# Will this change to a Trainium2 kernel pass its check?

The kernel runs 3 model parts in a row (internvit, dcn, santa) on the 8 cores of one Trainium2 chip. It is written with Tile and Bass and kept as a source tree under src/, which a build step joins into one file. The check builds it, runs it in the instruction-level simulator with the race detector on, and compares the outputs with a reference. The source before the change passes.

## The change

~~~diff
--- a/src/internvit/enter.py
+++ b/src/internvit/enter.py
@@ -8,6 +8,7 @@
     pp = k.arena.pp
     with k.flows.section("vit_attention") as f:
         k.stream.issue(f, "c0")
+        k.spid = k.nc.sync.partition_id()
         turn, proj = Turn(k, f, v), Project(k, f, v)
         vbank = [pp[2][:, i, :].rearrange("p (b c) -> p b c", b=4) for i in range(2)]
         turn.block(2)
@@ -26,17 +27,17 @@
         proj.inverses([pp[2][:, i, :] for i in range(2)], pp[0][:, 0, :])
         proj.close(1, 0, kbank)
         proj.close(0, 0, qbank)
+        f.pe.wait(proj.spreadable)
+        proj.values(0, vbank[0], xa, 0)
+        proj.values(0, vbank[0], xa, 1)
         f.pe.wait(proj.done[1, 0, 1])
         proj.heads(1, 1, kbank, xb)
         proj.close(1, 1, kbank)
         turned = k.late.turn(f, turn.out[7], pp[3][:, 1, :].bitcast(BF16))
-        f.pe.wait(proj.spreadable)
-        proj.values(0, vbank[0], xa, 0)
+        proj.values(1, vbank[1], xb, 0)
         att.max_unit(f, 0, 0, [proj.done[1, 0, 0], proj.done[0, 0, 0], proj.done[1, 1, 0], proj.columns])
-        proj.values(0, vbank[0], xa, 1)
+        proj.values(1, vbank[1], xb, 1)
         att.max_unit(f, 0, 1, [turned])
-        proj.values(1, vbank[1], xb, 0)
-        proj.values(1, vbank[1], xb, 1)
         att.max_unit(f, 0, 2)
         att.max_unit(f, 0, 3)
         f.pe.wait(proj.done[0, 0, 1])
--- a/src/internvit/ln1.py
+++ b/src/internvit/ln1.py
@@ -17,34 +17,41 @@
         f.load(f.act, k.sems.early, v.gb[:, i, :], ins[cfg.N + n].rearrange("(p j) -> p j", p=P))
     for b, n in enumerate("qkv"):
         e = f.load(f.act, k.sems.early, v.brow[0:1, b, :], ins[cfg.N + "b_" + n].rearrange("(o c) -> o c", o=1))
+    issued = f.act.tick(k.nc.scalar.copy(v.lnv[:], k.c.turn[:]))
     k.nc.scalar.preload_act_table_set(LOG_EXP)
     quarter(0)
     weights = [f.load(f.sp, k.sems.w[b], v.wraw[:, b], ins[cfg.N + "w_" + n].rearrange("(p j) c -> p j c", p=P)) for b, n in enumerate("qkv")]
     for mark in weights:
         f.finish(mark, v.wraw)
+    f.sp.wait(issued)
     for i in range(1, 4):
         quarter(i)
     f.finish(k.late.load(f, f.sp, k.sems.late), v.pk1)
-    k.spid = k.nc.sync.partition_id()
-    pairs = x[0:384, :].rearrange("(n t) c -> t n c", t=2)
-    for at, n, rows in ((0, 24, pairs[1]), (24, 24, pairs[0]), (48, 16, x[384:512, :]), (64, 64, x[512:1024, :])):
-        own = f.load(f.sp, k.sems.own[1], v.xo[at : at + n, :], rows[bass.ds(k.spid * n, n), :])
-    f.finish(own, v.xo)
     return xl, e, weights
+def own_rows(k, v):
+    pairs = k.ins[cfg.N + "x"][0:384, :].rearrange("(n t) c -> t n c", t=2)
+    x = k.ins[cfg.N + "x"]
+    with k.flows.section("vit_own") as f:
+        pid = k.nc.gpsimd.partition_id()
+        for at, n, rows in ((0, 24, pairs[1]), (24, 24, pairs[0]), (48, 16, x[384:512, :]), (64, 64, x[512:1024, :])):
+            own = f.load(f.pool, k.sems.own[1], v.xo[at : at + n, :], rows[bass.ds(pid * n, n), :])
+        f.finish(own, v.xo)
 def padding(k, v):
     with k.flows.section("vit_padding") as f:
         f.finish(f.dve.tick(k.nc.vector.memset(v.srall[:], 0.0)), v.srall)
-        f.finish(f.dve.tick(k.nc.vector.memset(v.lift[:], 0.0)), v.lift)
-def statistics(k, v, prepare):
+def statistics(k, v, rows_of_bias, scale_weights):
     nc, c, pp = k.nc, k.c, k.arena.pp
     with k.flows.section("vit_statistics") as f:
         xl, e, weights = start_loads(k, f, v)
         zeroed = f.dve.tick(nc.vector.memset(v.bsel[:], 0.0))
+        f.finish(f.dve.tick(nc.vector.memset(v.lift[:], 0.0)), v.lift)
         fixed_parts(k, f, v)
         warm(k, pp[1][:, 0, :], 16)
         turn = Turn(k, f, v)
         f.pe.wait(v.loaded[0])
         turn.block(0)
+        turn.block(1)
+        warm(k, pp[1][:, 0, :], 24)
         f.dve.wait(statistics_of(k, f, v.st6, v.xl, 2, xl))
         m = aggregate(k, f, [v.mr[:, 0:2]], [v.st6[:]])
         f.act.wait(m)
@@ -52,11 +59,11 @@
         f.act.wait(m)
         nc.scalar.activation(v.mr[:, 1:2], v.lnv[:], ACT.Exp, scale=0.5)
         m = f.act.tick(nc.scalar.activation(v.mr[:, 2:3], v.lnv[:], ACT.Exp, scale=-0.5))
-        turn.block(1)
         f.dve.wait(zeroed, e)
         nc.vector.tensor_copy(v.gain[:], v.gb[:, 0, :])
         bsel = f.dve.tick(nc.vector.tensor_copy(v.bsel[:, :, 3:6], v.gb[:, 1, :].unsqueeze(2).broadcast_to([P, cfg.KB, 3])))
         f.finish(bsel, v.bsel, v.gain, v.gb, v.brow)
+        rows_of_bias(f, bsel, *weights)
         f.dve.wait(m)
         m = f.dve.tick(nc.vector.tensor_copy(v.t9[:, :, 0], v.mr[:]))
         nc.vector.tensor_copy(v.t9[:, :, 2], v.mr[:])
@@ -69,7 +76,7 @@
         m = f.dve.tick(nc.vector.tensor_copy(v.sr[0:ROWS, :], out))
         f.finish(m, v.sr, v.mr, v.t9, v.lnv, v.xl, v.st6, c.eps6, pp[2])
         f.finish(t, c.ident, c.ones, pp[1])
-        prepare(f, bsel, *weights)
+        scale_weights(f, bsel, *weights)
         for b, pair in ((0, pp[0]), (1, pp[3])):
             f.finish(turn.out[b], v.xnT, pair)
 def fixed_parts(k, f, v):
--- a/src/internvit/qkv.py
+++ b/src/internvit/qkv.py
@@ -4,18 +4,22 @@
 from src.common.types import ACT, ALU, P
 def lift_rows(k):
     return k.arena.pp[2][0:ROWS, 1, 0:384]
-def prepare(k, f, v, bsel, *weights):
+def rows_of_bias(k, f, v, bsel, *weights):
     nc, c, out = k.nc, k.c, lift_rows(k)
     f.pe.wait(bsel, *weights)
     for j in range(cfg.KB):
         nc.tensor.matmul(out, v.bsel[:, j, :], v.wraw[:, :, j, :], start=j == 0, stop=False)
     m = f.pe.tick(nc.tensor.matmul(out, c.pos[0:1, :], v.brow[0:1, :, :], start=False, stop=False))
     f.finish(m, v.wraw, v.bsel, v.brow, c.pos, k.arena.pp[2])
+def scale_weights(k, f, v, bsel, *weights):
+    nc = k.nc
     f.act.wait(bsel, *weights)
     f.dve.wait(bsel, *weights)
-    for j in range(4):
-        a = nc.scalar.activation(v.ws[:, :, j, :], v.wraw[:, :, j, :], ACT.Identity, scale=v.gain[:, j : j + 1])
-        d = nc.vector.tensor_scalar(v.ws[:, :, 4 + j, :], v.wraw[:, :, 4 + j, :], v.gain[:, 4 + j : 5 + j], None, ALU.mult)
+    for j in range(cfg.KB):
+        if j < 2:
+            a = nc.scalar.activation(v.ws[:, :, j, :], v.wraw[:, :, j, :], ACT.Identity, scale=v.gain[:, j : j + 1])
+        else:
+            d = nc.vector.tensor_scalar(v.ws[:, :, j, :], v.wraw[:, :, j, :], v.gain[:, j : j + 1], None, ALU.mult)
     for m in (f.act.tick(a), f.dve.tick(d)):
         f.finish(m, v.ws, v.wraw, v.gain)
 class Project:
--- a/src/schedule.py
+++ b/src/schedule.py
@@ -1,4 +1,5 @@
 import concourse.bass as bass
+from src.common import consts
 from src.common.types import P
 from src.dcn import cross0, cross1, finish, weights
 from src.internvit import enter, half_b, ln1, qkv
@@ -15,13 +16,15 @@
     pp, tiles = k.arena.pp, arrivals(v, m, d, s)
     att = Attend(k, v, (pp[0], pp[3]), [pp[2][:, i, :] for i in range(2)], [pp[1][:, i, :] for i in range(2)])
     ln1.padding(k, v)
+    consts.make(k)
     with k.x.line(SEMS, [t[:] for t in tiles]) as line:
         internvit(k, line, v, m, d, s, att)
         dcn(k, line, m, d, s)
         tokens(k, line, m, d, s)
 def internvit(k, line, v, m, d, s, att):
-    ln1.statistics(k, v, lambda f, *ready: qkv.prepare(k, f, v, *ready))
+    ln1.statistics(k, v, lambda f, *ready: qkv.rows_of_bias(k, f, v, *ready), lambda f, *ready: qkv.scale_weights(k, f, v, *ready))
     line.gather((v.srall[0 : ln1.ROWS], v.sr[0 : ln1.ROWS], "R p c -> S p R c"))
+    ln1.own_rows(k, v)
     enter.run(k, v, att)
     enter.to_owners(line, v.mixa, v.gotA)
     line.settle()
--- a/src/setup.py
+++ b/src/setup.py
@@ -1,5 +1,4 @@
 from types import SimpleNamespace
-from src.common import consts
 from src.common.params import Pack
 from src.dcn import config as dcn
 from src.dcn import plan as dplan
@@ -13,7 +12,6 @@
     sem, ins = k.tc.alloc_semaphore, k.ins
     some = lambda name, n: [sem(f"{name}{i}") for i in range(n)]
     k.sems = SimpleNamespace(x=some("x", 4), own=some("own", 2), w=some("w", 3), early=sem("early"), late=sem("late"), tail=sem("tail"), rows=sem("rows"))
-    consts.make(k)
     k.stream.plan(vit.loads(ins) + dcn.loads(ins) + santa.loads(ins), SLOTS)
     place, over = k.arena.place, k.arena.over_slots
     v, m, d, s = place("vit", vplan.ENTER), place("mlp", vplan.MLP), place("dcn", dplan.PLACES), place("santa", splan.PLACES)
~~~

## Review

The change moves row loads from the sync engine to GpSimd and into another section, moves the sync engine's partition id to another section, and puts the constants and the bias rows at other places in the order. What does src/internvit/ln1.py hold before the change, in its load, padding and statistics parts?

~~~text
$ cat -n src/internvit/ln1.py | sed -n '1,80p'
1	import concourse.bass as bass
2	from src.internvit import config as cfg
3	from src.common.norm import aggregate
4	from src.common.norm import statistics as statistics_of
5	from src.common.pe import warm
6	from src.common.types import ACT, LOG_EXP, P
7	ROWS = 9
8	DVE_COPIES = (3, 5)
9	def start_loads(k, f, v):
10	    ins, x, v.loaded = k.ins, k.ins[cfg.N + "x"], []
11	    def quarter(i):
12	        v.loaded.append(f.load(f.sp, k.sems.x[i], v.xs[i][:], x[256 * i : 256 * i + 256, :].rearrange("(p t) c -> p t c", t=2)))
13	        f.finish(v.loaded[i], v.xs[i])
14	    k.apid = k.nc.scalar.partition_id()
15	    xl = f.load(f.act, k.sems.own[0], v.xl[:], x[bass.ds(k.apid * P, P), :])
16	    for i, n in enumerate(("g_a", "b_a")):
17	        f.load(f.act, k.sems.early, v.gb[:, i, :], ins[cfg.N + n].rearrange("(p j) -> p j", p=P))
18	    for b, n in enumerate("qkv"):
19	        e = f.load(f.act, k.sems.early, v.brow[0:1, b, :], ins[cfg.N + "b_" + n].rearrange("(o c) -> o c", o=1))
20	    k.nc.scalar.preload_act_table_set(LOG_EXP)
21	    quarter(0)
22	    weights = [f.load(f.sp, k.sems.w[b], v.wraw[:, b], ins[cfg.N + "w_" + n].rearrange("(p j) c -> p j c", p=P)) for b, n in enumerate("qkv")]
23	    for mark in weights:
24	        f.finish(mark, v.wraw)
25	    for i in range(1, 4):
26	        quarter(i)
27	    f.finish(k.late.load(f, f.sp, k.sems.late), v.pk1)
28	    k.spid = k.nc.sync.partition_id()
29	    pairs = x[0:384, :].rearrange("(n t) c -> t n c", t=2)
30	    for at, n, rows in ((0, 24, pairs[1]), (24, 24, pairs[0]), (48, 16, x[384:512, :]), (64, 64, x[512:1024, :])):
31	        own = f.load(f.sp, k.sems.own[1], v.xo[at : at + n, :], rows[bass.ds(k.spid * n, n), :])
32	    f.finish(own, v.xo)
33	    return xl, e, weights
34	def padding(k, v):
35	    with k.flows.section("vit_padding") as f:
36	        f.finish(f.dve.tick(k.nc.vector.memset(v.srall[:], 0.0)), v.srall)
37	        f.finish(f.dve.tick(k.nc.vector.memset(v.lift[:], 0.0)), v.lift)
38	def statistics(k, v, prepare):
39	    nc, c, pp = k.nc, k.c, k.arena.pp
40	    with k.flows.section("vit_statistics") as f:
41	        xl, e, weights = start_loads(k, f, v)
42	        zeroed = f.dve.tick(nc.vector.memset(v.bsel[:], 0.0))
43	        fixed_parts(k, f, v)
44	        warm(k, pp[1][:, 0, :], 16)
45	        turn = Turn(k, f, v)
46	        f.pe.wait(v.loaded[0])
47	        turn.block(0)
48	        f.dve.wait(statistics_of(k, f, v.st6, v.xl, 2, xl))
49	        m = aggregate(k, f, [v.mr[:, 0:2]], [v.st6[:]])
50	        f.act.wait(m)
51	        m = f.act.tick(nc.scalar.activation(v.lnv[:], v.mr[:, 1:2], ACT.Ln, bias=c.eps6[:]))
52	        f.act.wait(m)
53	        nc.scalar.activation(v.mr[:, 1:2], v.lnv[:], ACT.Exp, scale=0.5)
54	        m = f.act.tick(nc.scalar.activation(v.mr[:, 2:3], v.lnv[:], ACT.Exp, scale=-0.5))
55	        turn.block(1)
56	        f.dve.wait(zeroed, e)
57	        nc.vector.tensor_copy(v.gain[:], v.gb[:, 0, :])
58	        bsel = f.dve.tick(nc.vector.tensor_copy(v.bsel[:, :, 3:6], v.gb[:, 1, :].unsqueeze(2).broadcast_to([P, cfg.KB, 3])))
59	        f.finish(bsel, v.bsel, v.gain, v.gb, v.brow)
60	        f.dve.wait(m)
61	        m = f.dve.tick(nc.vector.tensor_copy(v.t9[:, :, 0], v.mr[:]))
62	        nc.vector.tensor_copy(v.t9[:, :, 2], v.mr[:])
63	        f.dve.wait(m)
64	        m = f.dve.tick(nc.vector.tensor_sub(v.t9[:, :, 1], v.mr[:], v.t9[:, :, 0]))
65	        f.pe.wait(m)
66	        out = pp[2][0:ROWS, 0, 0:P]
67	        t = f.pe.tick(nc.tensor.matmul(out, v.t9[:].rearrange("p a b -> p (a b)"), c.ident[:], start=True, stop=True))
68	        f.dve.wait(t)
69	        m = f.dve.tick(nc.vector.tensor_copy(v.sr[0:ROWS, :], out))
70	        f.finish(m, v.sr, v.mr, v.t9, v.lnv, v.xl, v.st6, c.eps6, pp[2])
71	        f.finish(t, c.ident, c.ones, pp[1])
72	        prepare(f, bsel, *weights)
73	        for b, pair in ((0, pp[0]), (1, pp[3])):
74	            f.finish(turn.out[b], v.xnT, pair)
75	def fixed_parts(k, f, v):
76	    on_pool = ((v.va[:, 0, :, 64:128], 1.0, ()), (v.va[:, 1, :, 0:64], 1.0, (v.va,)), (v.mneg[:], 0.0, (v.mneg,)))
77	    on_dve = ((v.ka[64:128, :, :], 0.0, ()), (v.ka[64:65, :, :], 1.0, (v.ka,)), (v.qa[64:128, :, :], 0.0, (v.qa,)))
78	    for lane, parts in ((f.pool, on_pool), (f.dve, on_dve)):
79	        for part, value, tensors in parts:
80	            m = lane.tick(lane.eng.memset(part, value))
~~~

The lines show v.lift zeroed in the padding section, and v.lnv first written at line 51. What files does src/ hold, so that consts and flows can be found?

~~~text
$ wc -l src/*
    1 src/NAME
  206 src/build.py
   35 src/common/arena.py
   37 src/common/consts.py
   70 src/common/exchange.py
   50 src/common/flow.py
   17 src/common/kernel.py
   30 src/common/norm.py
   30 src/common/params.py
   18 src/common/pe.py
   29 src/common/stream.py
    9 src/common/types.py
    7 src/dcn/config.py
   76 src/dcn/cross0.py
   91 src/dcn/cross1.py
   61 src/dcn/finish.py
   12 src/dcn/parts.py
   45 src/dcn/plan.py
   16 src/dcn/rows.py
   22 src/dcn/weights.py
  103 src/internvit/attend.py
   17 src/internvit/config.py
   66 src/internvit/enter.py
   31 src/internvit/feed.py
   41 src/internvit/half_b.py
  102 src/internvit/ln1.py
   94 src/internvit/mlp.py
   53 src/internvit/norm2.py
   66 src/internvit/plan.py
   78 src/internvit/qkv.py
   23 src/main.py
   28 src/outputs.py
    8 src/santa/config.py
   33 src/santa/down.py
   49 src/santa/mlp.py
   29 src/santa/plan.py
   52 src/santa/up.py
   95 src/schedule.py
   35 src/setup.py
 1865 total
~~~

The listing names src/common/consts.py and src/common/flow.py; by the diff, v.lnv would gain a scalar copy out of k.c.turn in start_loads. Which engine writes each constant in src/common/consts.py, and which waits stand behind them?

~~~text
$ cat -n src/common/consts.py | sed -n '1,60p'
1	from src.common.arena import CONST_AT, CONST_BYTES
2	from src.common.types import ALU, BF16, F32, P
3	PLACES = {
4	    "identf": ([P], F32, 0),
5	    "ident": ([P], BF16, 512),
6	    "ones": ([P], BF16, 768),
7	    "eps6": ([1], F32, 1024),
8	    "eps5": ([1], F32, 1056),
9	    "neg": ([9], BF16, 1088),
10	    "pos": ([9], BF16, 1120),
11	    "invs": ([P], BF16, 1152),
12	    "inv": ([1], BF16, 1408),
13	    "rest": ([1], F32, 1440),
14	    "turn": ([1], F32, 1472),
15	}
16	def make(k):
17	    c, nc = k.arena.place("const", PLACES, CONST_AT, CONST_BYTES), k.nc
18	    k.c = c
19	    with k.flows.section("consts") as f:
20	        m = f.pool.tick(nc.gpsimd.memset(c.identf[:], 1.0))
21	        f.pool.wait(m)
22	        m = f.pool.tick(nc.gpsimd.affine_select(out=c.identf[:], in_=c.identf[:], compare_op=ALU.is_equal, fill=0.0, base=0, pattern=[[-1, P]], channel_multiplier=1))
23	        f.dve.wait(m)
24	        nc.vector.tensor_copy(c.ident[:], c.identf[:])
25	        nc.vector.memset(c.ones[:], 1.0)
26	        nc.vector.memset(c.eps6[:], 1e-6)
27	        nc.vector.memset(c.eps5[:], 1e-5)
28	        for t, at, value in ((c.neg, 0, -1.0), (c.pos, 3, 1.0)):
29	            m = f.dve.tick(nc.vector.memset(t[:], 0.0))
30	            f.dve.wait(m)
31	            nc.vector.memset(t[:, at : at + 3], value)
32	        nc.vector.tensor_add(c.invs[:], c.identf[:, 6:7].broadcast_to([P, P]), c.identf[:, 7:8].broadcast_to([P, P]))
33	        nc.vector.tensor_add(c.inv[:], c.identf[:, 6:7], c.identf[:, 7:8])
34	        m = f.dve.tick(nc.vector.tensor_add(c.rest[:], c.identf[:, 2:3], c.identf[:, 5:6]))
35	        f.dve.wait(m)
36	        f.dve.tick(nc.vector.tensor_scalar(c.turn[:], c.rest[:], -2.0, 1.0, ALU.mult, ALU.add))
37	        f.end(*(getattr(c, n) for n in PLACES), lanes=("dve",))
~~~

Lines 20 to 36 of consts.py put the constants on the pool and vector engines, with c.turn written last at line 36; line 37 ends the section with lanes dve. What do section, wait, tick, load, finish and end do in src/common/flow.py?

~~~text
$ cat -n src/common/flow.py | sed -n '1,50p'
1	from contextlib import contextmanager
2	ENGINES = ("pe", "act", "dve", "pool", "sp")
3	SETS = 3
4	class Lane:
5	    def __init__(self, eng, sem, section):
6	        self.eng, self.sem, self.section, self.n, self.seen = eng, sem, section, 0, {}
7	    def tick(self, ins):
8	        ins.then_inc(self.sem, 1)
9	        self.n += 1
10	        return (self.sem, self.n, self.section)
11	    def wait(self, *marks):
12	        for mark in marks:
13	            if mark is not None and mark[2] == self.section and self.seen.get(id(mark[0]), 0) < mark[1]:
14	                self.seen[id(mark[0])] = mark[1]
15	                self.eng.wait_ge(mark[0], mark[1])
16	class Flow:
17	    def __init__(self, done, lanes, section):
18	        self.done, self.lanes, self.section, self.loads = done, lanes, section, {}
19	        for name, lane in lanes.items():
20	            setattr(self, name, lane)
21	    def load(self, lane, sem, out, in_):
22	        lane.eng.dma_start(out=out, in_=in_).then_inc(sem, 16)
23	        self.loads[sem] = self.loads.get(sem, 0) + 16
24	        return (sem, self.loads[sem], self.section)
25	    def finish(self, mark, *tensors):
26	        self.done.setdefault(mark[:2], []).extend(t[:] for t in tensors)
27	    def end(self, *tensors, lanes=ENGINES):
28	        for name in lanes:
29	            if self.lanes[name].n:
30	                self.finish((self.lanes[name].sem, self.lanes[name].n), *tensors)
31	class Flows:
32	    def __init__(self, tc):
33	        nc = tc.nc
34	        self.tc, self.count = tc, 0
35	        self.engines = dict(pe=nc.tensor, act=nc.scalar, dve=nc.vector, pool=nc.gpsimd, sp=nc.sync)
36	        shared = dict(pool=tc.alloc_semaphore("pool"), sp=None)
37	        self.sems = [shared | {e: tc.alloc_semaphore(f"{e}{i}") for e in ENGINES[:3]} for i in range(SETS)]
38	    @contextmanager
39	    def section(self, name):
40	        sems = self.sems[self.count % SETS]
41	        self.count += 1
42	        done = {}
43	        flow = Flow(done, {e: Lane(self.engines[e], sems[e], self.count) for e in ENGINES}, self.count)
44	        with self.tc.tile_critical(name=name, done=done):
45	            yield flow
46	            for lane in flow.lanes.values():
47	                if lane.n:
48	                    done.setdefault((lane.sem, lane.n), [])
49	            for sem, n in flow.loads.items():
50	                done.setdefault((sem, n), [])
~~~

Flow.py shows three semaphore sets taken by section count (line 40), one pool semaphore shared by every set (line 36), no sync-engine semaphore, and waits ignoring marks of other sections (line 13). Which pages in docs describe tile_critical, its done argument and its boundary waits?

~~~text
$ grep -rnE 'tile_critical|done=' docs
(library or docs, not printed)
~~~

The grep in docs pointed to 02-tile.md lines 118 to 160, where critical sections and done= are described. Where do waits fall with done=?

~~~text
$ cat -n docs/trainium-docs/programming-models/02-tile.md | sed -n '116,176p'
(library or docs, not printed)
~~~

The page says that a tensor placed with alloc_sbuf_tensor_at and missing from done= keeps the drains, with a warning, that code behind the section which depends on what the body does with a listed tile waits for that tile's value, and that order among the instructions of a body is the kernel's. Among the hazards are the lnv overwrite without a wait, c.turn missing from done= and PSUM banks. What do Project and the lift code in src/internvit/qkv.py wait on?

~~~text
$ cat -n src/internvit/qkv.py | sed -n '1,78p'
1	from src.internvit import config as cfg
2	from src.internvit.ln1 import ROWS
3	from src.common.pe import accumulate
4	from src.common.types import ACT, ALU, P
5	def lift_rows(k):
6	    return k.arena.pp[2][0:ROWS, 1, 0:384]
7	def prepare(k, f, v, bsel, *weights):
8	    nc, c, out = k.nc, k.c, lift_rows(k)
9	    f.pe.wait(bsel, *weights)
10	    for j in range(cfg.KB):
11	        nc.tensor.matmul(out, v.bsel[:, j, :], v.wraw[:, :, j, :], start=j == 0, stop=False)
12	    m = f.pe.tick(nc.tensor.matmul(out, c.pos[0:1, :], v.brow[0:1, :, :], start=False, stop=False))
13	    f.finish(m, v.wraw, v.bsel, v.brow, c.pos, k.arena.pp[2])
14	    f.act.wait(bsel, *weights)
15	    f.dve.wait(bsel, *weights)
16	    for j in range(4):
17	        a = nc.scalar.activation(v.ws[:, :, j, :], v.wraw[:, :, j, :], ACT.Identity, scale=v.gain[:, j : j + 1])
18	        d = nc.vector.tensor_scalar(v.ws[:, :, 4 + j, :], v.wraw[:, :, 4 + j, :], v.gain[:, 4 + j : 5 + j], None, ALU.mult)
19	    for m in (f.act.tick(a), f.dve.tick(d)):
20	        f.finish(m, v.ws, v.wraw, v.gain)
21	class Project:
22	    def __init__(self, k, f, v):
23	        self.k, self.f, self.v, self.done = k, f, v, {}
24	        rows = v.srall[:].rearrange("p r c -> p (r c)")
25	        self.halves = [rows[:, cfg.HALF * h : cfg.HALF * (h + 1)].rearrange("p (n t) -> p t n", t=2) for h in range(2)]
26	    def rows(self, half, b):
27	        return self.halves[half][:, b // 2, P * (b % 2) : P * (b % 2) + P]
28	    def lift(self):
29	        f, v, nc, c, out = self.f, self.v, self.k.nc, self.k.c, lift_rows(self.k)
30	        for j in range(cfg.KB):
31	            ins = nc.tensor.matmul(out, c.neg[:], v.ws[:, :, j, :], start=False, stop=j == cfg.KB - 1)
32	        m = f.pe.tick(ins)
33	        f.dve.wait(m)
34	        nc.vector.tensor_copy(v.head[0:ROWS, :], out)
35	        m = f.dve.tick(nc.vector.tensor_scalar(v.tail[0:ROWS, :], out, c.rest[0:ROWS, :], None, ALU.mult))
36	        f.dve.wait(m)
37	        self.const = f.dve.tick(nc.vector.scalar_tensor_tensor(v.lift[0:ROWS, :], v.head[0:ROWS, :], c.turn[0:ROWS, :], v.tail[0:ROWS, :], ALU.mult, ALU.add))
38	    def inverses(self, banks, columns):
39	        f, v, nc, c = self.f, self.v, self.k.nc, self.k.c
40	        for half in range(2):
41	            m = f.pe.tick(nc.tensor.matmul(banks[half], c.invs[:], self.halves[half], start=True, stop=True))
42	            f.act.wait(m)
43	            self.spreadable = f.act.tick(nc.scalar.copy(v.rsb[:, half, :], banks[half]))
44	        for b in range(8):
45	            ins = nc.tensor.matmul(columns[:, b : b + 1], self.rows(b // 4, b % 4), c.inv[:], start=True, stop=True)
46	        m = f.pe.tick(ins)
47	        f.dve.wait(m)
48	        self.columns = f.dve.tick(nc.vector.tensor_copy(v.rscol[:], columns[:, 0:8]))
49	    def heads(self, i, half, bank, xt, blocks=range(cfg.KB)):
50	        f, v, nc = self.f, self.v, self.k.nc
51	        s = slice(half * cfg.HALF, (half + 1) * cfg.HALF)
52	        f.pe.wait(*xt)
53	        for j in blocks:
54	            nc.tensor.matmul(bank, v.ws[:, i, j, :], v.xnT[:, j, s], start=j == 0, stop=False)
55	    def close(self, i, half, bank):
56	        f, v, nc = self.f, self.v, self.k.nc
57	        s = slice(half * cfg.HALF, (half + 1) * cfg.HALF)
58	        f.pe.wait(self.const)
59	        m = f.pe.tick(nc.tensor.matmul(bank, v.lift[:, P * i : P * (i + 1)], self.halves[half], start=False, stop=True))
60	        f.dve.wait(m, self.spreadable)
61	        for h in range(cfg.HEADS):
62	            a = slice(64 * h, 64 * h + 64)
63	            ins = nc.vector.scalar_tensor_tensor((v.qa, v.ka)[i][0:64, h, s], bank[a, :], (cfg.SCALE, 1.0)[i], v.rsb[a, half, :], ALU.mult, ALU.mult)
64	            self.done[i, half, h] = f.dve.tick(ins)
65	    def values(self, half, bank, xt, part):
66	        f, v, nc = self.f, self.v, self.k.nc
67	        f.pe.wait(*xt, self.const)
68	        for b in (2 * part, 2 * part + 1):
69	            p = half * 4 + b
70	            terms = [(v.xnT[:, j, p * P : (p + 1) * P], v.ws[:, 2, j, :]) for j in range(cfg.KB)]
71	            ins = accumulate(self.k, bank[:, b, :], terms + [(self.rows(half, b), v.lift[:, 2 * P :])])
72	        m = f.pe.tick(ins)
73	        if part:
74	            f.dve.wait(m, self.columns)
75	            for h in range(cfg.HEADS):
76	                c = slice(64 * h, 64 * h + 64)
77	                ins = nc.vector.tensor_mul(v.va[:, h, 4 * half : 4 * half + 4, c], bank[:, :, c], v.rscol[:, 4 * half : 4 * half + 4].unsqueeze(2).broadcast_to([P, 4, 64]))
78	            self.done["v", half] = f.dve.tick(ins)
~~~

In qkv.py, values() waits on PE for xt and const and on DVE for columns, but not for spreadable. Which order in src/internvit/enter.py guards banks pp[2]?

~~~text
$ cat -n src/internvit/enter.py | sed -n '1,66p'
1	from src.internvit.ln1 import Turn
2	from src.internvit.qkv import Project
3	from src.common.pe import warm
4	from src.common.types import BF16
5	def to_owners(line, mix, got):
6	    line.swap((got, mix[:].rearrange("p (s q) -> p s q", s=8), "R p s q -> s p R q"))
7	def run(k, v, att):
8	    pp = k.arena.pp
9	    with k.flows.section("vit_attention") as f:
10	        k.stream.issue(f, "c0")
11	        turn, proj = Turn(k, f, v), Project(k, f, v)
12	        vbank = [pp[2][:, i, :].rearrange("p (b c) -> p b c", b=4) for i in range(2)]
13	        turn.block(2)
14	        turn.block(3)
15	        proj.lift()
16	        xa = [turn.out[i] for i in range(2, 4)]
17	        kbank, qbank = pp[1][:, 0, :], pp[1][:, 1, :]
18	        proj.heads(1, 0, kbank, xa)
19	        turn.block(4)
20	        turn.block(5)
21	        proj.heads(0, 0, qbank, xa)
22	        turn.block(6)
23	        turn.block(7)
24	        xb = [turn.out[i] for i in range(4, 8)]
25	        f.pe.wait(proj.const, turn.out[6])
26	        proj.inverses([pp[2][:, i, :] for i in range(2)], pp[0][:, 0, :])
27	        proj.close(1, 0, kbank)
28	        proj.close(0, 0, qbank)
29	        f.pe.wait(proj.done[1, 0, 1])
30	        proj.heads(1, 1, kbank, xb)
31	        proj.close(1, 1, kbank)
32	        turned = k.late.turn(f, turn.out[7], pp[3][:, 1, :].bitcast(BF16))
33	        f.pe.wait(proj.spreadable)
34	        proj.values(0, vbank[0], xa, 0)
35	        att.max_unit(f, 0, 0, [proj.done[1, 0, 0], proj.done[0, 0, 0], proj.done[1, 1, 0], proj.columns])
36	        proj.values(0, vbank[0], xa, 1)
37	        att.max_unit(f, 0, 1, [turned])
38	        proj.values(1, vbank[1], xb, 0)
39	        proj.values(1, vbank[1], xb, 1)
40	        att.max_unit(f, 0, 2)
41	        att.max_unit(f, 0, 3)
42	        f.pe.wait(proj.done[0, 0, 1])
43	        proj.heads(0, 1, qbank, xb, range(4))
44	        f.pe.wait(proj.done["v", 1], proj.done["v", 0])
45	        warm(k, pp[2][:, 1, :], 4)
46	        att.max_row(f, 0)
47	        proj.heads(0, 1, qbank, xb, range(4, 8))
48	        proj.close(0, 1, qbank)
49	        projected = att.projected(f)
50	        att.mixfree = [proj.done[1, 1, 1], proj.done[0, 1, 1]]
51	        att.stage(f, 0, True)
52	        att.stage(f, 1, True, v.mixa)
53	        att.stage(f, 2, True, v.mixa)
54	        k.stream.issue(f, "su0", att.mixfree[1])
55	        last = att.read[att.blocks - 1]
56	        f.finish(att.mixfree[1], v.mixa, v.rc)
57	        f.finish(att.exps[att.blocks - 1], pp[2])
58	        f.finish(att.row[3], v.qa, pp[0], pp[3])
59	        f.finish(last, pp[1], v.qa, v.ka, v.va, v.pT, k.c.ident)
60	        f.finish(projected, v.xnT)
61	        f.finish(att.read[0], v.srall, v.lift, k.c.invs, k.c.inv)
62	        f.finish(proj.done[0, 1, 1], v.rsb)
63	        f.finish(proj.done["v", 1], v.rscol)
64	        f.finish(proj.const, v.head, v.tail, k.c.rest, k.c.turn)
65	        f.finish(turned, v.cols1, v.cols1b)
66	        f.finish(att.rowed, v.mneg, v.ws, v.pk1, k.c.ones, k.c.neg)
~~~

The enter.py order matters together with the banks that max_unit touches, and these lines hold some of its calls and the marks passed to them. Which PSUM banks and semaphore marks do the units in src/internvit/attend.py write, read and wait on?

~~~text
$ cat -n src/internvit/attend.py | sed -n '1,70p'
1	from src.internvit import config as cfg
2	from src.common.types import ACT, ALU, AX, P
3	STAGES = [(0, 0), (0, 1), (1, 0), (1, 1)]
4	RING = 4
5	UNITS_AT = (0, 1, 3, 4)
6	class Attend:
7	    def __init__(self, k, v, maxbufs, scorebanks, mixbanks):
8	        self.k, self.v, self.maxbufs, self.scorebanks, self.mixbanks = k, v, maxbufs, scorebanks, mixbanks
9	        self.units, self.free = 0, [None, None]
10	        self.exps, self.summed = {}, {}
11	        self.blocks, self.read = 0, {}
12	        self.row, self.mixfree, self.rcfree = {}, [None, None], None
13	    def max_unit(self, f, s, qb, after=()):
14	        half, h = STAGES[s]
15	        v, nc = self.v, self.k.nc
16	        u = self.units % 2
17	        buf, q = self.maxbufs[u], half * cfg.HALF + qb * P
18	        f.pe.wait(self.free[u], *after)
19	        for j in range(2):
20	            ins = nc.tensor.matmul(buf[:, j, :], v.qa[:, h, q : q + P], v.ka[:, h, 512 * j : 512 * j + 512], start=True, stop=True)
21	        m = f.pe.tick(ins)
22	        f.dve.wait(m)
23	        self.free[u] = f.dve.tick(nc.vector.tensor_reduce(v.mneg[:, s % 2, qb, 64:65], buf[:], AX.XY, ALU.max, negate=True))
24	        self.units += 1
25	    def projected(self, f):
26	        return (f.pe.sem, f.pe.n, f.pe.section)
27	    def max_row(self, f, s):
28	        half, h = STAGES[s]
29	        v, nc = self.v, self.k.nc
30	        u = self.units % 2
31	        buf = self.maxbufs[u][:, 0, :]
32	        f.pe.wait(self.free[u], self.free[1 - u])
33	        for qb in range(4):
34	            ins = nc.tensor.matmul(buf[0:72, qb * P : (qb + 1) * P], v.mneg[:, s % 2, qb, :], self.k.c.ident[:], start=True, stop=True)
35	        m = self.rowed = f.pe.tick(ins)
36	        f.dve.wait(m)
37	        self.free[u] = self.row[s] = f.dve.tick(nc.vector.tensor_copy(v.qa[64:65, h, half * cfg.HALF : (half + 1) * cfg.HALF], buf[64:65, 0:512]))
38	        self.units += 1
39	    def score(self, f, s, kb):
40	        half, h = STAGES[s]
41	        v, nc = self.v, self.k.nc
42	        n = self.blocks
43	        f.pe.wait(self.row[s], self.exps.get(n - 2))
44	        bank = self.scorebanks[n % 2]
45	        m = f.pe.tick(nc.tensor.matmul(bank, v.ka[:, h, kb * P : (kb + 1) * P], v.qa[:, h, half * cfg.HALF : (half + 1) * cfg.HALF], start=True, stop=True))
46	        f.act.wait(m, self.read.get(n - RING))
47	        self.exps[n] = f.act.tick(nc.scalar.activation(v.pT[:, n % RING, :], bank, ACT.Exp))
48	        self.blocks += 1
49	    def mix(self, f, s, kb):
50	        h = STAGES[s][1]
51	        v, nc = self.v, self.k.nc
52	        n = self.blocks - 1 - (self.last - kb)
53	        f.pe.wait(self.exps[n], self.mixfree[s % 2] if kb == 0 else None)
54	        self.read[n] = f.pe.tick(nc.tensor.matmul(self.mixbanks[s % 2], v.va[:, h, kb, :], v.pT[:, n % RING, :], start=kb == 0, stop=kb == 7))
55	    def invert(self, f, s, step):
56	        h = STAGES[s][1]
57	        v, nc = self.v, self.k.nc
58	        a, z = slice(64 * h, 64 * h + 64), slice(64 - 64 * h, P - 64 * h)
59	        rc = v.rc[a, :]
60	        if step == 0:
61	            f.act.wait(self.summed[s])
62	            self.log = f.act.tick(nc.scalar.activation(rc, self.mixbanks[s % 2][z, :], ACT.Ln))
63	        else:
64	            f.act.wait(self.log)
65	            self.inverse = f.act.tick(nc.scalar.activation(rc, rc, ACT.Exp, scale=-1.0))
66	    def divide(self, f, s, out):
67	        h = STAGES[s][1]
68	        v, nc = self.v, self.k.nc
69	        a = slice(64 * h, 64 * h + 64)
70	        f.dve.wait(self.inverse, self.summed[s])
~~~

In enter.py every moved values() call stays behind proj.spreadable or the same waits, and the max_unit banks are pp[0] and pp[3] by schedule.py of the diff, so values banks in pp[2] gain no new user there. The lnv overwrite on the scalar engine without a wait needs a rule for two writes of one engine. What do docs say about same-engine order, write after write and the race detector?

~~~text
$ grep -rnE '[Ss]ame engine|same-engine|race detector|write-after-write|WAW|in program order' docs
(library or docs, not printed)
~~~

The grep pointed to 02-vector-engine.md line 325 for unwaited same-engine pairs. Does the vector page say whether a later write on the same engine over an earlier write needs a wait?

~~~text
$ cat -n docs/trainium-docs/engines/02-vector-engine.md | sed -n '318,334p'
(library or docs, not printed)
~~~

Vector page line 325 warns about a read after a write on one engine; the lnv pair is a write over a write, so it stays open. Where does src/ zero memory and then write it again on one engine, and which of those places hold a wait between?

~~~text
$ grep -rnE 'memset|zeroed|cleared|\.wait\(m\)$' src
src/internvit/attend.py:22:        f.dve.wait(m)
src/internvit/attend.py:36:        f.dve.wait(m)
src/internvit/qkv.py:33:        f.dve.wait(m)
src/internvit/qkv.py:36:        f.dve.wait(m)
src/internvit/qkv.py:42:            f.act.wait(m)
src/internvit/qkv.py:47:        f.dve.wait(m)
src/internvit/ln1.py:36:        f.finish(f.dve.tick(k.nc.vector.memset(v.srall[:], 0.0)), v.srall)
src/internvit/ln1.py:37:        f.finish(f.dve.tick(k.nc.vector.memset(v.lift[:], 0.0)), v.lift)
src/internvit/ln1.py:42:        zeroed = f.dve.tick(nc.vector.memset(v.bsel[:], 0.0))
src/internvit/ln1.py:50:        f.act.wait(m)
src/internvit/ln1.py:52:        f.act.wait(m)
src/internvit/ln1.py:56:        f.dve.wait(zeroed, e)
src/internvit/ln1.py:60:        f.dve.wait(m)
src/internvit/ln1.py:63:        f.dve.wait(m)
src/internvit/ln1.py:65:        f.pe.wait(m)
src/internvit/ln1.py:80:            m = lane.tick(lane.eng.memset(part, value))
src/internvit/ln1.py:81:            lane.wait(m)
src/dcn/rows.py:12:    f.dve.wait(m)
src/dcn/finish.py:10:    f.dve.wait(m)
src/dcn/finish.py:42:            f.pe.wait(m)
src/dcn/finish.py:44:            f.dve.wait(m)
src/dcn/weights.py:21:    f.dve.wait(m)
src/common/params.py:19:        f.dve.wait(m)
src/common/norm.py:17:    f.act.wait(m)
src/common/consts.py:20:        m = f.pool.tick(nc.gpsimd.memset(c.identf[:], 1.0))
src/common/consts.py:21:        f.pool.wait(m)
src/common/consts.py:23:        f.dve.wait(m)
src/common/consts.py:25:        nc.vector.memset(c.ones[:], 1.0)
src/common/consts.py:26:        nc.vector.memset(c.eps6[:], 1e-6)
src/common/consts.py:27:        nc.vector.memset(c.eps5[:], 1e-5)
src/common/consts.py:29:            m = f.dve.tick(nc.vector.memset(t[:], 0.0))
src/common/consts.py:30:            f.dve.wait(m)
src/common/consts.py:31:            nc.vector.memset(t[:, at : at + 3], value)
src/common/consts.py:35:        f.dve.wait(m)
src/santa/up.py:24:        f.dve.wait(m)
src/santa/up.py:26:        f.act.wait(m)
~~~

Lines of src/ put a wait between a memset and a second write on the same engine at consts.py 29 to 31, at ln1.py 42 to 58 and in the loop at ln1.py 80 to 81, while lnv gets none in the diff. The unwaited lnv overwrite and c.turn outside done= are still open. How does the check judge the changed kernel?

## Verdict

1. The change adds a scalar copy of c.turn into v.lnv, moves bias rows, turn.block(1) and values() earlier, moves consts.make out of setup to behind the padding, and loads v.xo from GpSimd.
2. PSUM: values() uses pp[2] behind proj.spreadable, set after both copies in inverses(); max_unit uses pp[0] and pp[3] (schedule.py 16). Bias rows use pp[2] bank 1, the statistics product bank 0. Closed.
3. v.lift: its memset still is listed in done= before vit_attention, so Tile orders the later write. Closed.
4. c.turn is read in vit_statistics but listed under no key there. By the Tile page that keeps drains with a warning, likely only slower.
5. v.lnv: the copy ticks the scalar semaphore and the sync engine waits for it. The Ln activation at ln1.py 51 writes the same bytes after waiting for the vector aggregate, which does not follow from that tick. Between two instructions of one body Tile puts no wait. Comparable double writes carry one (consts.py 29 to 31, ln1.py 42 and 56). No line read states the detector's rule for two writes of one engine, so this stays open; it weighs most and likely is reported as a data race.

Forecast: data race.

## The check

~~~text
tile_stack_internvit_dcn_santa.py: 37 modules, 1710 lines
E   concourse.bass_interp.WorkerRaceCondition: Worker process crashed during simulation: 1 (exit code 1), 2 (exit code 1), 3 (exit code 1), 4 (exit code 1), 5 (exit code 1), 6 (exit code 1), 7 (exit code 1), 8 (exit code 1)
E   Worker 1 raised bass_rust.RaceCondition: Single-core race (core 0)
E   WRITE(timed_kernel/vit_lnv_142) without proper synchronization with prior op WRITE(timed_kernel/vit_lnv_142) which is Activation instruction #7, but this WRITE is only synchronized with Activation instructions through #0.
E   Prior Instruction I-315 : ACT TensorCopy wait:S[DMAHOSTGEN0_88]>=16 out=[dt.float32@timed_kernel/vit_lnv_142_set:[[1, 128], [1, 1]]] in=[dt.float32@timed_kernel/const_turn_278_set:[[1, 128], [1, 1]]]  update:S[act2]++1 layer=timed_kernel
E   Current Instruction I-413 : ACT Activation wait:S[dve2]>=7 out=[dt.float32@timed_kernel/vit_lnv_142_set:[[1, 128], [1, 1]]] in=[dt.float32@timed_kernel/vit_mr_151_set+1:[[3, 128], [1, 1]], dt.float32@timed_kernel/const_eps6_271_set:[[1, 128], [1, 1]], 1, 0] func=ActivationFunctionType.Ln  update:S[act2]++1 layer=timed_kernel
E   Prior WRITE AP: PhysicalAccessPattern(ap=[[1, 128], [1, 1]], offset=0, dtype=dt.float32, dynamic_ap_info=None, memref='timed_kernel/vit_lnv_142', memsetref='timed_kernel/vit_lnv_142_set', shape_register=None, bass_ap=None)
E   Current WRITE AP: PhysicalAccessPattern(ap=[[1, 128], [1, 1]], offset=0, dtype=dt.float32, dynamic_ap_info=None, memref='timed_kernel/vit_lnv_142', memsetref='timed_kernel/vit_lnv_142_set', shape_register=None, bass_ap=None)
E   Shadow view of prior WRITE:78
E   Shadow view of current WRITE:78
E   Prior Instruction Traceback:
E     File "test_sim_stack_internvit_dcn_santa.py", line 1161, in test_tile_stack_internvit_dcn_santa
E       _rtest()
E     File "test_sim_stack_internvit_dcn_santa.py", line 867, in test_tile_stack_internvit_dcn_santa
E       _ret = tile_stack_internvit_dcn_santa_kernel(tc, ins, outs)
E     File "src/main.py:23, in tile_stack_internvit_dcn_santa_kernel
E       schedule__run(k)
E     File "src/schedule.py:21, in schedule__run
E       schedule__internvit(k, line, v, m, d, s, att)
E     File "src/schedule.py:25, in schedule__internvit
E       internvit_ln1__statistics(k, v, lambda f, *ready: internvit_qkv__rows_of_bias(k, f, v, *ready), lambda f, *ready: internvit_qkv__scale_weights(k, f, v, *ready))
E     File "src/internvit/ln1.py:45, in internvit_ln1__statistics
E       xl, e, weights = internvit_ln1__start_loads(k, f, v)
E     File "src/internvit/ln1.py:20, in internvit_ln1__start_loads
E       issued = f.act.tick(k.nc.scalar.copy(v.lnv[:], k.c.turn[:]))
E   Current Instruction Traceback:
E     File "test_sim_stack_internvit_dcn_santa.py", line 1161, in test_tile_stack_internvit_dcn_santa
E       _rtest()
E     File "test_sim_stack_internvit_dcn_santa.py", line 867, in test_tile_stack_internvit_dcn_santa
E       _ret = tile_stack_internvit_dcn_santa_kernel(tc, ins, outs)
E     File "src/main.py:23, in tile_stack_internvit_dcn_santa_kernel
E       schedule__run(k)
E     File "src/schedule.py:21, in schedule__run
E       schedule__internvit(k, line, v, m, d, s, att)
E     File "src/schedule.py:25, in schedule__internvit
E       internvit_ln1__statistics(k, v, lambda f, *ready: internvit_qkv__rows_of_bias(k, f, v, *ready), lambda f, *ready: internvit_qkv__scale_weights(k, f, v, *ready))
E     File "src/internvit/ln1.py:58, in internvit_ln1__statistics
E       m = f.act.tick(nc.scalar.activation(v.lnv[:], v.mr[:, 1:2], common_types__ACT.Ln, bias=c.eps6[:]))
E   caused by RuntimeError: in instruction I-413: OpDebugInfo(OpDebugInfoData { op_name: None, tensorizer_id: None, filename: Some("tile_stack_internvit_dcn_santa.py"), lineno: Some(1240), bass_funcname: Some("internvit_ln1__statistics"), kernel_name: Some("test_tile_stack_internvit_dcn_santa:timed_kernel"), 
E   (The other workers' errors are in this exception's `raised`, and on stderr.)
1 failed
~~~

## Finding the cause

The output shows a data race as answered: two writes of vit_lnv on the scalar engine, the Ln activation synchronized only through instruction #0 while the copy is #7. Does check.log also warn about drains or about c.turn missing from done=?

~~~text
$ grep -rnE 'drain|[Ww]arn|done=|const_turn' check.log
1:WARNING: tile_critical section (traced at src/common/flow.py:44) still waits and drains, because done= leaves out timed_kernel/const_turn_278
531:E   Prior Instruction I-315 : ACT TensorCopy wait:S[DMAHOSTGEN0_88]>=16 out=[dt.float32@timed_kernel/vit_lnv_142_set:[[1, 128], [1, 1]]] in=[dt.float32@timed_kernel/const_turn_278_set:[[1, 128], [1, 1]]]  update:S[act2]++1 layer=timed_kernel
573:WARNING  concourse:_compat.py:1116 tile_critical section (traced at src/common/flow.py:44) still waits and drains, because done= leaves out timed_kernel/const_turn_278
~~~

In the changed src/internvit/ln1.py, what stands between the scalar copy into v.lnv and the Ln activation on the scalar engine?

~~~text
$ cat -n src/internvit/ln1.py | sed -n '9,62p'
9	def start_loads(k, f, v):
10	    ins, x, v.loaded = k.ins, k.ins[cfg.N + "x"], []
11	    def quarter(i):
12	        v.loaded.append(f.load(f.sp, k.sems.x[i], v.xs[i][:], x[256 * i : 256 * i + 256, :].rearrange("(p t) c -> p t c", t=2)))
13	        f.finish(v.loaded[i], v.xs[i])
14	    k.apid = k.nc.scalar.partition_id()
15	    xl = f.load(f.act, k.sems.own[0], v.xl[:], x[bass.ds(k.apid * P, P), :])
16	    for i, n in enumerate(("g_a", "b_a")):
17	        f.load(f.act, k.sems.early, v.gb[:, i, :], ins[cfg.N + n].rearrange("(p j) -> p j", p=P))
18	    for b, n in enumerate("qkv"):
19	        e = f.load(f.act, k.sems.early, v.brow[0:1, b, :], ins[cfg.N + "b_" + n].rearrange("(o c) -> o c", o=1))
20	    issued = f.act.tick(k.nc.scalar.copy(v.lnv[:], k.c.turn[:]))
21	    k.nc.scalar.preload_act_table_set(LOG_EXP)
22	    quarter(0)
23	    weights = [f.load(f.sp, k.sems.w[b], v.wraw[:, b], ins[cfg.N + "w_" + n].rearrange("(p j) c -> p j c", p=P)) for b, n in enumerate("qkv")]
24	    for mark in weights:
25	        f.finish(mark, v.wraw)
26	    f.sp.wait(issued)
27	    for i in range(1, 4):
28	        quarter(i)
29	    f.finish(k.late.load(f, f.sp, k.sems.late), v.pk1)
30	    return xl, e, weights
31	def own_rows(k, v):
32	    pairs = k.ins[cfg.N + "x"][0:384, :].rearrange("(n t) c -> t n c", t=2)
33	    x = k.ins[cfg.N + "x"]
34	    with k.flows.section("vit_own") as f:
35	        pid = k.nc.gpsimd.partition_id()
36	        for at, n, rows in ((0, 24, pairs[1]), (24, 24, pairs[0]), (48, 16, x[384:512, :]), (64, 64, x[512:1024, :])):
37	            own = f.load(f.pool, k.sems.own[1], v.xo[at : at + n, :], rows[bass.ds(pid * n, n), :])
38	        f.finish(own, v.xo)
39	def padding(k, v):
40	    with k.flows.section("vit_padding") as f:
41	        f.finish(f.dve.tick(k.nc.vector.memset(v.srall[:], 0.0)), v.srall)
42	def statistics(k, v, rows_of_bias, scale_weights):
43	    nc, c, pp = k.nc, k.c, k.arena.pp
44	    with k.flows.section("vit_statistics") as f:
45	        xl, e, weights = start_loads(k, f, v)
46	        zeroed = f.dve.tick(nc.vector.memset(v.bsel[:], 0.0))
47	        f.finish(f.dve.tick(nc.vector.memset(v.lift[:], 0.0)), v.lift)
48	        fixed_parts(k, f, v)
49	        warm(k, pp[1][:, 0, :], 16)
50	        turn = Turn(k, f, v)
51	        f.pe.wait(v.loaded[0])
52	        turn.block(0)
53	        turn.block(1)
54	        warm(k, pp[1][:, 0, :], 24)
55	        f.dve.wait(statistics_of(k, f, v.st6, v.xl, 2, xl))
56	        m = aggregate(k, f, [v.mr[:, 0:2]], [v.st6[:]])
57	        f.act.wait(m)
58	        m = f.act.tick(nc.scalar.activation(v.lnv[:], v.mr[:, 1:2], ACT.Ln, bias=c.eps6[:]))
59	        f.act.wait(m)
60	        nc.scalar.activation(v.mr[:, 1:2], v.lnv[:], ACT.Exp, scale=0.5)
61	        m = f.act.tick(nc.scalar.activation(v.mr[:, 2:3], v.lnv[:], ACT.Exp, scale=-0.5))
62	        f.dve.wait(zeroed, e)
~~~

check.log line 1 warns that a section traced at src/common/flow.py:44 still waits and drains because const_turn_278 is left out of done=, which fits vit_statistics, where no key lists c.turn; lines 20 to 58 of ln1.py show no scalar wait for the copy's own tick. Does the check pass once the scalar engine waits for that tick?

The message names two writes of vit_lnv on the scalar engine: the copy at src/internvit/ln1.py line 20 and the Ln activation at line 58, the second synchronized with scalar instructions through #0 while the copy is #7. The copy ticks the scalar semaphore to 1, and line 26 makes the sync engine wait for that tick, but the scalar engine itself does not. At line 57 it waits for the vector aggregate, whose order does not follow from the copy. Between two instructions of one section's body Tile puts no wait. The added line 20 of the change set this off, because it takes lnv as scratch. The warning in check.log about c.turn missing from done= is a separate matter of kept drains and is left as it is.

~~~diff
--- a/src/internvit/ln1.py
+++ b/src/internvit/ln1.py
@@ -24,6 +24,7 @@
     for mark in weights:
         f.finish(mark, v.wraw)
     f.sp.wait(issued)
+    f.act.wait(issued)
     for i in range(1, 4):
         quarter(i)
     f.finish(k.late.load(f, f.sp, k.sems.late), v.pk1)
~~~

The scalar engine would wait for its own tick 1 ahead of the turn copies and the Ln activation, so the two writes of lnv become ordered. The copy stands earlier on the same engine. The check likely passes, with the drain warning still printed.

~~~text
tile_stack_internvit_dcn_santa.py: 37 modules, 1711 lines
Relative error of output 0 in the simulator: 2.665e-03
Relative error of output 1 in the simulator: 4.486e-03
Relative error of output 2 in the simulator: 5.110e-03
1 passed
~~~

## Why

In src/internvit/ln1.py the change adds a scalar copy of c.turn into v.lnv, and the Ln activation later writes the same tile on the same engine. The copy ticks the scalar semaphore, act2 in the message, and f.sp.wait(issued) holds the sync engine for that tick, while the activation waited for dve2 at 7. The run raised RaceCondition: the later write was synchronized with scalar instructions through #0 only, while the copy was #7. With f.act.wait(issued) as the one added line the check passed, which bears the missing wait out.

In these runs a second scalar write of lnv failed without a wait for the first write's tick and held with one; the second write of bsel, behind its wait for zeroed, held before the change and in the version that passed.

Read before the verdict: src/internvit/ln1.py:1-80, src/common/consts.py:1-60, src/common/flow.py:1-50, docs/trainium-docs/programming-models/02-tile.md:116-176, src/internvit/qkv.py:1-78, src/internvit/enter.py:1-66, src/internvit/attend.py:1-70, docs/trainium-docs/engines/02-vector-engine.md:318-334.
